# Will this change to a Trainium2 kernel pass its check?

The kernel runs 3 model parts in a row (commandr, nemotron, minicpmd) on the 8 cores of one Trainium2 chip. It is written with Tile and Bass and kept as a source tree under src/, which a build step joins into one file. The check builds it, runs it in the instruction-level simulator with the race detector on, and compares the outputs with a reference. The source before the change passes.

## The change

~~~diff
--- a/src/commandr/layer.py
+++ b/src/commandr/layer.py
@@ -50,15 +50,17 @@
         pass
     buffers.make_out(k, b)
     b.yT = k.arena.get("c.yT", [P, OWN, TOKENS], BF)
-def hand_over(k, b, own, x_next, mean, filler):
+def hand_over(k, b, own, x_next, norm, filler):
     groups = out.first_half(k, b, (0, 1, 2, 3))
     filler.add(out.rest(k, b, (4, 5)))
     def finish(j, r):
         ps = handover.fold(k, 6 + j % 2, b.recv[j], [b.xT[:, j, 0:HALF]])
         k.nc.scalar.copy(out=own[:, j, :], in_=ps[:])
+        r.gather(x_next[:, :, j, :], own[:, j, :])
         k.nc.gpsimd.tensor_copy(out=b.yT[:, j, 0:HALF], in_=own[:, j, :])
-        r.gather(x_next[:, :, j, :], own[:, j, :])
-    with Round(k, [t[:] for t in b.recv] + [x_next[:]], 6) as r:
+        norm.add(own[:, j, :])
+    mine, everyone = norm.rows_buffers()
+    with Round(k, [t[:] for t in b.recv] + [x_next[:], everyone], 7) as r:
         for j, jobs in enumerate(groups):
             for _, begin, end in jobs:
                 begin()
@@ -67,11 +69,11 @@
             r.scatter(b.recv[j][:], b.part0[j][:])
             if j == 1:
                 finish(0, r)
-        filler.fill(2)
+        filler.fill(3)
         finish(1, r)
         filler.fill(4)
         finish(2, r)
-        mean.add([x_next[:, c, j, :] for j in range(2) for c in range(8)])
+        norm.rows()
+        r.gather_rows(everyone, mine)
         filler.fill(6)
-        mean.add([x_next[:, c, 2, :] for c in range(8)])
 
--- a/src/common/consts.py
+++ b/src/common/consts.py
@@ -11,6 +11,8 @@
     def more(self):
         self.ones = self.k.arena.get("k.ones", [P, P], BF)
         self.k.nc.gpsimd.memset(self.ones[:], 1.0)
+        self.ones32 = self.k.arena.get("k.ones32", [P, P], F32)
+        self.k.nc.gpsimd.memset(self.ones32[:], 1.0)
         self.mask = self.causal()
     def column(self, value):
         if value not in self.columns:
--- a/src/common/exchange.py
+++ b/src/common/exchange.py
@@ -16,6 +16,8 @@
         return self.cc.wait_inc(sem, inc, acquire=[dst])
     def gather(self, dst, src):
         return self._send(dst, src, repeat="R p f -> S p R f")
+    def gather_rows(self, dst, src):
+        return self._send(dst, src, repeat="R p f -> S (R p) f")
     def scatter(self, dst, src):
         return self._send(dst, src, rearrange="R p S f -> S p R f")
 
--- a/src/common/norms.py
+++ b/src/common/norms.py
@@ -1,4 +1,4 @@
-from src.common.hw import ACT, ALU, BF, F32, P
+from src.common.hw import ACT, ALU, CORES, F32, P
 def row_stats(k, name, parts, eps):
     nc = k.nc
     chunk = nc.vector.BN_STATS_FMAX
@@ -26,39 +26,44 @@
     k.nc.scalar.activation(out=out, in_=total, func=ACT.Ln, scale=1.0 / width, bias=bias)
     k.nc.scalar.activation(out=out, in_=out, func=ACT.Exp, scale=-0.5)
 class ColumnNorm:
-    def __init__(self, k, tiles, n, banks, tmp):
-        self.k, self.tiles, self.n, self.left = k, tiles, n, tiles
-        self.mean_bank, self.var_bank = banks
-        self.mean, self.rstd = tmp
-        self.total = k.arena.bank("mean", [P, n], F32, self.mean_bank)
-    def add(self, parts):
-        for part in parts:
-            first, self.left = self.left == self.tiles, self.left - 1
-            self.k.nc.tensor.matmul(self.total[:], lhsT=self.k.consts.ones[:], rhs=part, start=first, stop=self.left == 0)
-    def center(self, x, squares, out, width, eps, groups):
-        nc, n = self.k.nc, self.n
-        total = self.k.arena.bank("var", [P, n], F32, self.var_bank)
-        nc.vector.tensor_scalar(out=self.mean, in0=self.total[:], scalar1=1.0 / width, scalar2=None, op0=ALU.mult)
-        for i, g in enumerate(groups):
-            wide, sq = [P, g.stop - g.start, n], squares[i % 2]
-            nc.vector.tensor_tensor(out=out[:, g, :], in0=x[:, g, :], in1=self.mean.unsqueeze(1).to_broadcast(wide), op=ALU.subtract)
-            nc.scalar.activation(out=sq[:], in_=out[:, g, :], func=ACT.Square)
-            yield
-            for t in range(wide[1]):
-                tile = g.start + t
-                self.k.nc.tensor.matmul(total[:], lhsT=self.k.consts.ones[:], rhs=sq[:, t, :], start=tile == 0, stop=tile == self.tiles - 1)
-        power(self.k, self.rstd, total[:], width, eps)
-    def scale(self, out, gain, bias, groups):
-        nc, n = self.k.nc, self.n
-        for g in groups:
-            wide = [P, g.stop - g.start, n]
-            nc.vector.tensor_tensor(out=out[:, g, :], in0=out[:, g, :], in1=self.rstd.unsqueeze(1).to_broadcast(wide), op=ALU.mult)
-            for t in range(g.start, g.stop):
-                part, by, plus = out[:, t, :], gain[:, t : t + 1], bias[:, t : t + 1]
-                if t % 2:
-                    nc.scalar.activation(out=part, in_=part, func=ACT.Identity, scale=by, bias=plus)
-                else:
-                    nc.vector.tensor_scalar(out=part, in0=part, scalar1=by, scalar2=plus, op0=ALU.mult, op1=ALU.add)
+    def __init__(self, k, name, tiles, n, bank):
+        self.k, self.name, self.tiles, self.n, self.done = k, name, tiles, n, 0
+        self.sums = k.arena.bank("sums", [P, 2, n], F32, bank)
+    def add(self, part):
+        k, i = self.k, self.done
+        self.done += 1
+        last = self.done == self.tiles
+        sq = k.arena.get(f"{self.name}.sq", [P, self.n], F32, part=i * self.n * 4)
+        k.nc.scalar.activation(out=sq[:], in_=part, func=ACT.Square)
+        k.nc.tensor.matmul(self.sums[:, 0, :], lhsT=k.consts.ones[:], rhs=part, start=i == 0, stop=False, skip_group_check=True)
+        k.nc.tensor.matmul(self.sums[:, 1, :], lhsT=k.consts.ones32[:], rhs=sq[:], start=False, stop=last, skip_group_check=True)
+    def rows_buffers(self):
+        self.mine = self.k.arena.get(f"{self.name}.mine", [1, 2, self.n], F32)
+        self.all = self.k.arena.get(f"{self.name}.all", [CORES, 2 * self.n], F32)
+        return self.mine[:].rearrange("p a n -> p (a n)"), self.all[:]
+    def rows(self):
+        self.k.nc.vector.tensor_copy(out=self.mine[:], in_=self.sums[0:1, :, :])
+    def finish(self, bank, mean, rstd, width, eps):
+        k, nc = self.k, self.k.nc
+        total = k.arena.bank("stats", [P, 2, self.n], F32, bank)
+        nc.tensor.matmul(total[:].rearrange("p a n -> p (a n)"), lhsT=k.consts.ones32[0:CORES, :], rhs=self.all[:], start=True, stop=True)
+        nc.vector.tensor_scalar(out=mean, in0=total[:, 0, :], scalar1=1.0 / width, scalar2=None, op0=ALU.mult)
+        nc.vector.tensor_tensor(out=rstd, in0=mean, in1=mean, op=ALU.mult)
+        nc.vector.scalar_tensor_tensor(out=rstd, in0=total[:, 1, :], scalar=1.0 / width, in1=rstd, op0=ALU.mult, op1=ALU.subtract)
+        power(k, rstd, rstd, 1, eps)
+def column_scale(k, x, out, mean, rstd, gain, bias, groups):
+    nc = k.nc
+    n = x.shape[2]
+    for g in groups:
+        wide = [P, g.stop - g.start, n]
+        nc.vector.tensor_tensor(out=out[:, g, :], in0=x[:, g, :], in1=mean.unsqueeze(1).to_broadcast(wide), op=ALU.subtract)
+        nc.vector.tensor_tensor(out=out[:, g, :], in0=out[:, g, :], in1=rstd.unsqueeze(1).to_broadcast(wide), op=ALU.mult)
+        for t in range(g.start, g.stop):
+            part, by, plus = out[:, t, :], gain[:, t : t + 1], bias[:, t : t + 1]
+            if t % 2:
+                nc.scalar.activation(out=part, in_=part, func=ACT.Identity, scale=by, bias=plus)
+            else:
+                nc.vector.tensor_scalar(out=part, in0=part, scalar1=by, scalar2=plus, op0=ALU.mult, op1=ALU.add)
 def column_rms_norm(k, x, work, out, rstd, gain, width, eps, bank):
     _, tiles, n = x.shape
     k.nc.scalar.activation(out=work, in_=x, func=ACT.Square)
--- a/src/common/plan.py
+++ b/src/common/plan.py
@@ -11,5 +11,6 @@
     [(f"k.{name}", 2 * P, "start", "end") for name in ("ident", "ones", "mask", "crot", "nrot", "mrot")]
     + [("k.columns", 32 * 4, "start", "end")],
 )
+SHARED["k.ones32"] = (int(11.5 * KB), 4 * P, "start", "end")
 SHARED["ring"] = (RING * KB, (TOP - RING) * KB, "start", "end")
 
--- a/src/nemotron/layer.py
+++ b/src/nemotron/layer.py
@@ -5,9 +5,8 @@
 from src.common.hw import ALU, BF, CORES, F32, P
 from src.common.vectors import Vectors
 from src.nemotron import attention, mlp, qkv
-from src.nemotron.plan import GROUP
 from src.nemotron.config import D, EPS, HEADS, KT, LATE, NEXT, OWN, TOKENS, TT, UT
-GROUPS = [slice(i, i + GROUP) for i in range(0, KT, GROUP)]
+GROUPS = [slice(i, i + 3) for i in range(0, KT, 3)]
 def spread(tile):
     return [tile[:, 0:32], tile[:, 32:64]]
 def constants(k):
@@ -18,16 +17,15 @@
 def turn_constants(k, b, bank):
     b.columns = b.vectors.turn(bank)
     b.cos, b.sin = b.angles.turn(bank)
-def column_norm(k, banks):
-    return norms.ColumnNorm(k, KT, TOKENS, banks, [k.arena.get(f"n.{v}", [P, TOKENS], F32)[:] for v in ("mean", "rstd")])
-def normalize(k, b, x, norm, which, fill):
+def column_norm(k, bank):
+    return norms.ColumnNorm(k, "n", OWN, TOKENS, bank)
+def normalize(k, b, x, norm, which, bank, fill):
     b.h = k.arena.get({"a": "n.h", "m": "n.h2"}[which], [P, KT, TOKENS], BF)
-    squares = [k.arena.get(f"n.sq{i}", [P, GROUP, TOKENS], BF) for i in range(2)]
+    mean, rstd = (k.arena.get(f"n.{v}", [P, TOKENS], F32)[:] for v in ("mean", "rstd"))
+    norm.finish(bank, mean, rstd, D, EPS)
+    fill(2)
     view = x[:].rearrange("p r j t -> p (r j) t")
-    for _ in norm.center(view, squares, b.h, D, EPS, GROUPS):
-        fill(1)
-    fill(1)
-    norm.scale(b.h, b.columns[f"g_{which}"], b.columns[f"b_{which}"], GROUPS)
+    norms.column_scale(k, view, b.h, mean, rstd, b.columns[f"g_{which}"], b.columns[f"b_{which}"], GROUPS)
 def attend(k, b, fill):
     get = k.arena.get
     b.qraw = get("n.qraw", [P, HEADS, TOKENS], BF)
@@ -35,6 +33,7 @@
     b.qT = get("n.qT", [P, HEADS, TOKENS], BF)
     b.kT = get("n.kT", [P, TOKENS], BF)
     b.v = get("n.v", [P, TT, P], BF)
+    b.vraw = get("n.vraw", [P, TOKENS], BF)
     b.pA = get("n.pA", [P, HEADS, P], BF)
     b.pB = get("n.pB", [P, HEADS, TOKENS], BF)
     b.pTA = get("n.pTA", [P, HEADS, TOKENS], BF)
@@ -46,9 +45,10 @@
     qkv.project(k, b, (0, 1, 2))
     fill(2)
     qkv.rotate(k, b, (3, 6, 7))
+    qkv.turn_values(k, b, 2)
     fill(2)
     attention.run(k, b, ((0, 2), (6, 7), 0), lambda: fill(4))
-def middle(k, b, mean, fill):
+def middle(k, b, norm, fill):
     get = k.arena.get
     b.part = [get(f"n.part{j}", [P, CORES, TOKENS], BF) for j in range(OWN)]
     recv = [get(f"n.recv{j}", [P, CORES, TOKENS], BF) for j in range(OWN)]
@@ -59,9 +59,11 @@
     def finish(j, r):
         ps = handover.fold(k, 6 + j % 2, recv[j], [b.own0[:, j, :]])
         k.nc.scalar.copy(out=send[:, j, :], in_=ps[:])
+        r.gather(b.x1[:, :, j, :], send[:, j, :])
         k.nc.vector.tensor_copy(out=b.own1[:, j, :], in_=ps[:])
-        r.gather(b.x1[:, :, j, :], send[:, j, :])
-    with Round(k, [t[:] for t in recv] + [b.x1[:]], 6) as r:
+        norm.add(send[:, j, :])
+    mine, everyone = norm.rows_buffers()
+    with Round(k, [t[:] for t in recv] + [b.x1[:], everyone], 7) as r:
         for j in range(OWN):
             mlp.project(k, b, j, (0, 1, 2, 3), evac)
             r.scatter(recv[j][:], b.part[j][:])
@@ -71,11 +73,9 @@
         finish(1, r)
         fill(2)
         finish(2, r)
-        mean.add([b.x1[:, c, 0, :] for c in range(8)])
-        fill(2)
-        mean.add([b.x1[:, c, 1, :] for c in range(8)])
-        fill(4)
-        mean.add([b.x1[:, c, 2, :] for c in range(8)])
+        norm.rows()
+        r.gather_rows(everyone, mine)
+        fill(5)
 def feed(k, b, between):
     get = k.arena.get
     b.hid = get("n.hid", [P, UT, TOKENS], BF)
--- a/src/nemotron/plan.py
+++ b/src/nemotron/plan.py
@@ -4,7 +4,6 @@
 ROWS = OWN * TOKENS
 WIDE = KT * TOKENS * 2
 PART = CORES * TOKENS * 2
-GROUP = 6
 BUFFERS = {
     **pack(CONST + 6.5, [("n.columns", 4 * KT * 4, "start", "end"), ("n.cos", TOKENS * 2, "start", "end"), ("n.sin", TOKENS * 2, "start", "end")]),
     **pack(
@@ -28,13 +27,21 @@
             ("n.pB", HEADS * TOKENS * 2, "n.norm1", "n.attn"),
             ("n.pTA", HEADS * TOKENS * 2, "n.norm1", "n.attn"),
             ("n.pTB", HEADS * 64 * 2, "n.norm1", "n.attn"),
+            ("n.vraw", TOKENS * 2, "n.norm1", "n.attn"),
             ("n.soft", 64, "n.norm1", "n.attn"),
             ("n.rtmp", 2 * TOKENS * 4, "n.norm1", "n.attn"),
         ],
     ),
     **pack(LOW + 9, [(f"n.part{j}", PART, "n.proj", "n.proj") for j in range(OWN)]),
     **pack(LOW + 18.75, [("n.mixT", HEADS * TOKENS * 2, "n.norm1", "n.proj")]),
-    **pack(LOW + 20, [(f"n.sq{i}", GROUP * TOKENS * 2, "c.hand", "n.norm2") for i in range(2)]),
+    **pack(
+        LOW + 20,
+        [
+            ("n.sq", OWN * TOKENS * 4, "c.hand", "n.norm2"),
+            ("n.mine", 2 * TOKENS * 4, "c.hand", "n.norm2"),
+            ("n.all", 2 * TOKENS * 4, "c.hand", "n.norm2"),
+        ],
+    ),
     **pack(LOW + 27, [("n.x0", WIDE, "c.out0", "n.norm1")]),
     **pack(LOW + 27, [("n.x1", WIDE, "n.qkv", "n.norm2")]),
     **pack(
@@ -60,6 +67,6 @@
     ),
     **pack(LOW + 18.5, [("n.partB", KT * LATE * 2, "n.up", "n.sum")]),
     **pack(LOW + 53.25, [("n.recvB", KT * LATE * 2, "n.sum", "n.sum")]),
-    **pack(LOW + 39, [(f"n.all{t}", CORES * OWN * P * 2, "n.write", "n.write") for t in range(TT)]),
+    **pack(LOW + 39, [(f"n.out{t}", CORES * OWN * P * 2, "n.write", "n.write") for t in range(TT)]),
 }
 
--- a/src/nemotron/qkv.py
+++ b/src/nemotron/qkv.py
@@ -1,5 +1,5 @@
 from src.common import rope
-from src.common.hw import F32, P
+from src.common.hw import BF, F32, P
 from src.nemotron.config import HEADS, KT, TOKENS, TT
 HALF = KT // 2
 def weight(k, part, kt, cols):
@@ -8,28 +8,26 @@
     nc = k.nc
     low = k.arena.bank("nq", [P, 2, TOKENS], F32, banks[0])
     high = k.arena.bank("nqk", [P, 2, TOKENS], F32, banks[1])
-    val = k.arena.bank("nv", [P, TT, P], F32, banks[2])
-    jobs = [(low, 0, "q", 0), (low, 1, "q", 1), (high, 0, "q", 2), (high, 1, "k", 0)]
+    val = k.arena.bank("nv", [P, TOKENS], F32, banks[2])
+    jobs = [(low[:, 0, :], "q", 0), (low[:, 1, :], "q", 1), (high[:, 0, :], "k", 0), (high[:, 1, :], "q", 2), (val[:], "v", 0)]
     for kt in range(KT):
-        begin, end = kt == 0, kt == KT - 1
-        for ps, i, part, g in jobs:
+        for i, (ps, part, g) in enumerate(jobs):
             nc.tensor.matmul(
-                ps[:, i, :], lhsT=weight(k, part, kt, slice(g * P, (g + 1) * P)), rhs=b.h[:, kt, :],
-                start=begin and i == 0, stop=end and i == 1, skip_group_check=True,
-            )
-        for t in range(TT):
-            rows = min(P, TOKENS - t * P)
-            nc.tensor.matmul(
-                val[0:rows, t, :], lhsT=b.h[:, kt, t * P : t * P + rows], rhs=weight(k, "v", kt, slice(0, P)),
-                start=begin and t == 0, stop=end and t == TT - 1, skip_group_check=True,
+                ps, lhsT=weight(k, part, kt, slice(g * P, (g + 1) * P)), rhs=b.h[:, kt, :],
+                start=kt == 0 and i % 2 == 0, stop=kt == KT - 1 and i != 0 and i != 2, skip_group_check=True,
             )
     k.stream.free(*(f"n.{part}.{i}" for part in "qkv" for i in (0, HALF)))
+    nc.vector.tensor_copy(out=b.kraw[:], in_=high[:, 0, :])
+    nc.scalar.copy(out=b.vraw[:], in_=val[:])
+    nc.vector.tensor_copy(out=b.qraw[:, 2, :], in_=high[:, 1, :])
     nc.scalar.copy(out=b.qraw[:, 0:2, :], in_=low[:])
-    nc.vector.tensor_copy(out=b.kraw[:], in_=high[:, 1, :])
-    nc.vector.tensor_copy(out=b.qraw[:, 2, :], in_=high[:, 0, :])
+def turn_values(k, b, bank):
+    ps = k.arena.bank("nvflip", [P, TT, P], BF, bank)
     for t in range(TT):
         rows = min(P, TOKENS - t * P)
-        nc.scalar.copy(out=b.v[0:rows, t, :], in_=val[0:rows, t, :])
+        k.nc.tensor.transpose(out=ps[0:rows, t, :], in_=b.vraw[:, t * P : t * P + rows], identity=k.consts.ident[:])
+    k.nc.scalar.copy(out=b.v[:, 0, :], in_=ps[:, 0, :])
+    k.nc.scalar.copy(out=b.v[0 : TOKENS - P, 1, :], in_=ps[0 : TOKENS - P, 1, :])
 def rotate(k, b, banks):
     turn = k.consts.nrot
     rope.rotate(k, b.kT[:].unsqueeze(1), b.kraw[:].unsqueeze(1), turn, b.cos[:], b.sin[:], banks[0], b.rtmp[:, 0:1, :])
--- a/src/nemotron/write.py
+++ b/src/nemotron/write.py
@@ -19,7 +19,7 @@
         ps = transpose.blocks(k, "nflip", bank, [b.yT[:, j, t * P : t * P + rows] for j in range(OWN)], rows)
         k.nc.scalar.copy(out=b.ynat[0:rows, t, :, :], in_=ps[:])
 def send(k, b):
-    b.full = [k.arena.get(f"n.all{t}", [P, CORES, OWN * P], BF) for t in range(TT)]
+    b.full = [k.arena.get(f"n.out{t}", [P, CORES, OWN * P], BF) for t in range(TT)]
     root.send(k, [(b.full[t][:], b.ynat[:, t, :, :].rearrange("p j d -> p (j d)")) for t in range(TT)])
 def save(k, b, out, t):
     rows = min(P, TOKENS - t * P)
--- a/src/schedule.py
+++ b/src/schedule.py
@@ -65,15 +65,15 @@
         norms.tables(k)
         n.own0 = k.arena.get("n.own0", [P, OWN, TOKENS], BF)
         n.x0 = k.arena.get("n.x0", [P, CORES, OWN, TOKENS], BF)
-        mean = nemotron.column_norm(k, (0, 1))
-        commandr.hand_over(k, c, n.own0, n.x0, mean, filler)
-        nemotron.normalize(k, n, n.x0, mean, "a", fill)
+        norm = nemotron.column_norm(k, 0)
+        commandr.hand_over(k, c, n.own0, n.x0, norm, filler)
+        nemotron.normalize(k, n, n.x0, norm, "a", 1, fill)
         nemotron.attend(k, n, fill)
-        mean = nemotron.column_norm(k, (2, 3))
-        nemotron.middle(k, n, mean, fill)
+        norm = nemotron.column_norm(k, 2)
+        nemotron.middle(k, n, norm, fill)
         filler.drain()
         c_write.scatter(k, c)
-        nemotron.normalize(k, n, n.x1, mean, "m", fill)
+        nemotron.normalize(k, n, n.x1, norm, "m", 3, fill)
         filler.add(c_write.sums(k, c, (6, 7)) + c_write.flips(k, c, (4, 5)))
         def send():
             filler.drain()
~~~

## Review

The diff adds a seventh transfer, gather_rows, in src/common/exchange.py. This read asks how Round counts semaphores and sends, and how it waits for remote data.

~~~text
$ cat -n src/common/exchange.py | sed -n '1,60p'
1	from src.common.hw import GROUP
2	class Round:
3	    def __init__(self, k, outs, sends):
4	        self.k, self.used = k, 0
5	        self.guard = k.tc.collective(replica_groups=GROUP, shared_outs=list(outs), sems=sends)
6	    def __enter__(self):
7	        self.cc = self.guard.__enter__()
8	        return self
9	    def __exit__(self, *error):
10	        assert error[0] or self.used == len(self.cc.sems)
11	        return self.guard.__exit__(*error)
12	    def _send(self, dst, src, **form):
13	        sem = self.cc.sems[self.used]
14	        self.used += 1
15	        inc = self.cc.remote_dma_broadcast_einops(dst, src, remote_sem=sem, **form)
16	        return self.cc.wait_inc(sem, inc, acquire=[dst])
17	    def gather(self, dst, src):
18	        return self._send(dst, src, repeat="R p f -> S p R f")
19	    def scatter(self, dst, src):
20	        return self._send(dst, src, rearrange="R p S f -> S p R f")
~~~

Round takes one semaphore per send and asserts at exit that the count equals the number used; each send waits on its own semaphore with the destination acquired. The diff's ColumnNorm.add passes part=i*n*4 to arena.get. This read asks how the arena places a part and a bank.

~~~text
$ cat -n src/common/arena.py | sed -n '1,75p'
1	from src.common.hw import BANK, KB, width
2	from src.common.stages import INDEX
3	SBUF_BYTES = 207 * KB
4	BANKS = 8
5	def check(plan):
6	    rows = sorted(plan.items(), key=lambda row: row[1][0])
7	    for i, (name, (at, size, first, last)) in enumerate(rows):
8	        assert at % 32 == 0 and 0 <= at and at + size <= SBUF_BYTES, (name, at, size)
9	        assert INDEX[first] <= INDEX[last], name
10	        for other, (at2, _, first2, last2) in rows[i + 1 :]:
11	            if at2 >= at + size:
12	                break
13	            apart = INDEX[last] < INDEX[first2] or INDEX[last2] < INDEX[first]
14	            assert apart, f"{name} and {other} share bytes while both live"
15	class Arena:
16	    def __init__(self, tc, stack, plan):
17	        check(plan)
18	        self.plan = plan
19	        self.taken = set()
20	        self.sbuf = stack.enter_context(tc.sbuf_pool(name="arena", bufs=1))
21	        self.psum = stack.enter_context(tc.psum_pool(name="banks", bufs=1))
22	        self.count = 0
23	    def unique(self, name):
24	        self.count += 1
25	        return f"{name.replace('.', '_')}_{self.count}"
26	    def get(self, name, shape, dtype, part=0):
27	        at, size, _, _ = self.plan[name]
28	        need = width(dtype)
29	        for n in shape[1:]:
30	            need *= n
31	        assert part + need <= size, (name, shape, part + need, size)
32	        return self.at(name, shape, dtype, at + part)
33	    def at(self, name, shape, dtype, offset):
34	        label = self.unique(name)
35	        return self.sbuf.tile(list(shape), dtype, name=label, tag=label, offset=offset)
36	    def bank(self, name, shape, dtype, bank):
37	        need = width(dtype)
38	        for n in shape[1:]:
39	            need *= n
40	        assert bank * BANK + need <= BANKS * BANK, (name, bank, need)
41	        label = self.unique(name)
42	        return self.psum.tile(list(shape), dtype, name=label, tag=label, offset=bank * BANK)
~~~

In src/nemotron/plan.py the diff replaces the two n.sq rows by one and adds n.mine, n.all and n.vraw. This read asks at which offsets and until which phase their neighbours lie.

~~~text
$ cat -n src/nemotron/plan.py | sed -n '1,66p'
1	from src.common.hw import CORES, P
2	from src.common.plan import CONST, LOW, pack
3	from src.nemotron.config import HEADS, KT, LATE, NEXT, OWN, TOKENS, TT, UT
4	ROWS = OWN * TOKENS
5	WIDE = KT * TOKENS * 2
6	PART = CORES * TOKENS * 2
7	GROUP = 6
8	BUFFERS = {
9	    **pack(CONST + 6.5, [("n.columns", 4 * KT * 4, "start", "end"), ("n.cos", TOKENS * 2, "start", "end"), ("n.sin", TOKENS * 2, "start", "end")]),
10	    **pack(
11	        LOW + 65,
12	        [("n.rows", P * 2, "start", "c.ffn")]
13	        + [(f"n.{part}.table", TT * 32 * 2, "start", "c.ffn") for part in ("cos", "sin")]
14	        + [(f"n.{part}.wide", TT * P * 2, "start", "c.ffn") for part in ("cos", "sin")],
15	    ),
16	    **pack(LOW, [("n.h", WIDE, "c.out1", "n.qkv")]),
17	    **pack(LOW, [(f"n.recv{j}", PART, "n.attn", "n.proj") for j in range(OWN)]),
18	    **pack(LOW, [("n.h2", WIDE, "n.norm2", "n.up")]),
19	    **pack(
20	        LOW + 9,
21	        [
22	            ("n.qraw", HEADS * TOKENS * 2, "n.norm1", "n.attn"),
23	            ("n.kraw", TOKENS * 2, "n.norm1", "n.attn"),
24	            ("n.qT", HEADS * TOKENS * 2, "n.norm1", "n.attn"),
25	            ("n.kT", TOKENS * 2, "n.norm1", "n.attn"),
26	            ("n.v", TT * P * 2, "n.norm1", "n.attn"),
27	            ("n.pA", HEADS * P * 2, "n.norm1", "n.attn"),
28	            ("n.pB", HEADS * TOKENS * 2, "n.norm1", "n.attn"),
29	            ("n.pTA", HEADS * TOKENS * 2, "n.norm1", "n.attn"),
30	            ("n.pTB", HEADS * 64 * 2, "n.norm1", "n.attn"),
31	            ("n.soft", 64, "n.norm1", "n.attn"),
32	            ("n.rtmp", 2 * TOKENS * 4, "n.norm1", "n.attn"),
33	        ],
34	    ),
35	    **pack(LOW + 9, [(f"n.part{j}", PART, "n.proj", "n.proj") for j in range(OWN)]),
36	    **pack(LOW + 18.75, [("n.mixT", HEADS * TOKENS * 2, "n.norm1", "n.proj")]),
37	    **pack(LOW + 20, [(f"n.sq{i}", GROUP * TOKENS * 2, "c.hand", "n.norm2") for i in range(2)]),
38	    **pack(LOW + 27, [("n.x0", WIDE, "c.out0", "n.norm1")]),
39	    **pack(LOW + 27, [("n.x1", WIDE, "n.qkv", "n.norm2")]),
40	    **pack(
41	        LOW + 68.5,
42	        [
43	            ("n.own0", ROWS * 2, "c.out0", "n.proj"),
44	            ("n.mean", TOKENS * 4, "c.out0", "n.norm2"),
45	            ("n.rstd", TOKENS * 4, "c.out0", "n.norm2"),
46	            ("n.send", ROWS * 2, "c.out0", "n.norm2"),
47	            ("n.own1", ROWS * 4, "c.out0", "n.sum"),
48	        ],
49	    ),
50	    **pack(
51	        LOW + 9,
52	        [
53	            ("n.hid", UT * TOKENS * 2, "n.up", "n.down"),
54	            ("n.partA", KT * NEXT * 2, "n.up", "n.hand"),
55	            ("n.recvA", KT * NEXT * 2, "n.up", "n.hand"),
56	            ("n.yT", ROWS * 2, "n.up", "n.write"),
57	            ("n.next", OWN * NEXT * 2, "n.up", "n.hand"),
58	            ("n.ynat", TT * OWN * P * 2, "n.sum", "n.write"),
59	        ],
60	    ),
61	    **pack(LOW + 18.5, [("n.partB", KT * LATE * 2, "n.up", "n.sum")]),
62	    **pack(LOW + 53.25, [("n.recvB", KT * LATE * 2, "n.sum", "n.sum")]),
63	    **pack(LOW + 39, [(f"n.all{t}", CORES * OWN * P * 2, "n.write", "n.write") for t in range(TT)]),
64	}
~~~

The two files showed that check in src/common/arena.py asserts on plan rows that share bytes in common stages, but banks carry no plan at all; in the diff n.sq, n.mine and n.all sit from LOW+20. This listing asks how TOKENS, OWN, HEADS and the plan rows with their offsets are set.

~~~text
$ grep -rnE '(^ *\*\*pack|^(LOW|CONST|RING|TOP|KB|BANK|P|F32|BF|CORES|GROUP|TOKENS|OWN|HEADS|KT|TT|INDEX|STAGES|NAMES)\b.*=|^def pack|^def width|, P =|"start", "end"|"c\.(out0|out1|hand|ffn)", )' src
src/nemotron/config.py:3:TOKENS = 192
src/nemotron/config.py:4:TT = 2
src/nemotron/config.py:6:KT = D // P
src/nemotron/config.py:7:OWN = KT // CORES
src/nemotron/config.py:8:HEADS = 3
src/nemotron/plan.py:7:GROUP = 6
src/nemotron/plan.py:9:    **pack(CONST + 6.5, [("n.columns", 4 * KT * 4, "start", "end"), ("n.cos", TOKENS * 2, "start", "end"), ("n.sin", TOKENS * 2, "start", "end")]),
src/nemotron/plan.py:10:    **pack(
src/nemotron/plan.py:16:    **pack(LOW, [("n.h", WIDE, "c.out1", "n.qkv")]),
src/nemotron/plan.py:17:    **pack(LOW, [(f"n.recv{j}", PART, "n.attn", "n.proj") for j in range(OWN)]),
src/nemotron/plan.py:18:    **pack(LOW, [("n.h2", WIDE, "n.norm2", "n.up")]),
src/nemotron/plan.py:19:    **pack(
src/nemotron/plan.py:35:    **pack(LOW + 9, [(f"n.part{j}", PART, "n.proj", "n.proj") for j in range(OWN)]),
src/nemotron/plan.py:36:    **pack(LOW + 18.75, [("n.mixT", HEADS * TOKENS * 2, "n.norm1", "n.proj")]),
src/nemotron/plan.py:37:    **pack(LOW + 20, [(f"n.sq{i}", GROUP * TOKENS * 2, "c.hand", "n.norm2") for i in range(2)]),
src/nemotron/plan.py:38:    **pack(LOW + 27, [("n.x0", WIDE, "c.out0", "n.norm1")]),
src/nemotron/plan.py:39:    **pack(LOW + 27, [("n.x1", WIDE, "n.qkv", "n.norm2")]),
src/nemotron/plan.py:40:    **pack(
src/nemotron/plan.py:43:            ("n.own0", ROWS * 2, "c.out0", "n.proj"),
src/nemotron/plan.py:44:            ("n.mean", TOKENS * 4, "c.out0", "n.norm2"),
src/nemotron/plan.py:45:            ("n.rstd", TOKENS * 4, "c.out0", "n.norm2"),
src/nemotron/plan.py:46:            ("n.send", ROWS * 2, "c.out0", "n.norm2"),
src/nemotron/plan.py:47:            ("n.own1", ROWS * 4, "c.out0", "n.sum"),
src/nemotron/plan.py:50:    **pack(
src/nemotron/plan.py:61:    **pack(LOW + 18.5, [("n.partB", KT * LATE * 2, "n.up", "n.sum")]),
src/nemotron/plan.py:62:    **pack(LOW + 53.25, [("n.recvB", KT * LATE * 2, "n.sum", "n.sum")]),
src/nemotron/plan.py:63:    **pack(LOW + 39, [(f"n.all{t}", CORES * OWN * P * 2, "n.write", "n.write") for t in range(TT)]),
src/commandr/config.py:4:TOKENS = 384
src/commandr/config.py:5:TT = TOKENS // P
src/commandr/config.py:7:KT = D // P
src/commandr/config.py:8:HEADS = 4
src/commandr/config.py:14:OWN = 4
src/commandr/plan.py:6:    **pack(
src/commandr/plan.py:9:            ("c.columns", KT * 4, "start", "end"),
src/commandr/plan.py:10:            ("c.cos", TOKENS * 2, "start", "end"),
src/commandr/plan.py:11:            ("c.sin", TOKENS * 2, "start", "end"),
src/commandr/plan.py:15:    **pack(LOW, [("c.hT", KT * TOKENS * 2, "start", "c.ffn")]),
src/commandr/plan.py:16:    **pack(LOW, [(f"c.part0{j}", PART, "c.out0", "c.hand") for j in range(3)] + [(f"c.recv0{j}", PART, "c.out0", "c.hand") for j in range(3)]),
src/commandr/plan.py:17:    **pack(
src/commandr/plan.py:36:    **pack(LOW + 36, [("c.part1", 3 * PART, "c.out0", "c.sum")]),
(76 lines in all)
~~~

The arena and plan results left bank sharing open; the diff places sums in bank 0 and 2 and stats in bank 1 and 3, while out.first_half, out.rest and filler jobs run between. This read asks which banks src/commandr/out.py uses.

~~~text
$ cat -n src/commandr/out.py | sed -n '1,60p'
1	from src.commandr.config import BLOCKS, FT, HALF, HEADS, TOKENS
2	from src.common import gemm
3	from src.common.evac import Evacuator
4	from src.common.hw import CORES, F32, P
5	TILE_US = 1.1
6	def operands(k, b, tile, tokens):
7	    c, o = next((c, tile * P - c) for c, cols in BLOCKS if c <= tile * P < c + cols)
8	    w_o, w_down = k.stream[f"c.o.{c}"], k.stream[f"c.down.{c}"]
9	    pairs = [(w_o[:, g, o : o + P], b.mixT[:, g, tokens]) for g in range(HEADS)]
10	    return pairs + [(w_down[:, f, o : o + P], b.hidT[:, f, tokens]) for f in range(FT)]
11	def pair(k, b, parts, out, bank, evac, after=None):
12	    box = []
13	    def job(i):
14	        def start():
15	            if not i:
16	                box.append(k.arena.bank("out", [P, len(parts), HALF], F32, bank))
17	            gemm.accumulate(k, box[0][:, i, :], operands(k, b, *parts[i]))
18	            if i and after:
19	                after()
20	        return TILE_US, start, (lambda: evac.copy(out, box[0][:])) if i else None
21	    return [job(i) for i in range(2)]
22	def first_half(k, b, banks):
23	    evac = Evacuator(k)
24	    tokens = slice(0, HALF)
25	    res = []
26	    for j in range(3):
27	        jobs = []
28	        for i, core in enumerate(range(0, CORES, 2)):
29	            parts = [(core * 3 + j, tokens), ((core + 1) * 3 + j, tokens)]
30	            jobs += pair(k, b, parts, b.part0[j][:, core : core + 2, :], banks[i % len(banks)], evac)
31	        res.append(jobs)
32	    return res
33	def rest(k, b, banks):
34	    evac = Evacuator(k)
35	    free = lambda c: lambda: k.stream.free(f"c.o.{c}", f"c.down.{c}")
36	    jobs = []
37	    halves = [slice(0, HALF), slice(HALF, TOKENS)]
38	    part1 = b.part1[:].rearrange("p s j t -> p (s j) t")
39	    for t in range(0, 24, 2):
40	        after = free((t + 1) // 3 * 384 if t % 6 == 4 else t // 3 * 384) if t % 6 else None
41	        jobs += pair(k, b, [(t, halves[1]), (t + 1, halves[1])], part1[:, t : t + 2, :], banks[t // 2 % 2], evac, after)
42	    for core in range(CORES):
43	        after = free(3072 + core // 4 * 512) if core % 4 == 3 else None
44	        out = b.part3[:, core, :].rearrange("p (a t) -> p a t", a=2)
45	        jobs += pair(k, b, [(24 + core, half) for half in halves], out, banks[core % 2], evac, after)
46	    return jobs
~~~

The earlier results left the order of stages and of filler work open. The diff's hunk in src/schedule.py passes banks 0, 1, 2 and 3. This read asks what the filler holds in each phase and which banks its jobs are given.

~~~text
$ cat -n src/schedule.py | sed -n '20,98p'
20	from src.minicpmd.config import SEQ
21	from src.minicpmd.plan import BUFFERS as MINICPMD
22	from src.nemotron import layer as nemotron
23	from src.nemotron import loads as n_loads
24	from src.nemotron import mlp as n_mlp
25	from src.nemotron import write as n_write
26	from src.nemotron.config import EPS, NEXT, OWN, TOKENS
27	from src.nemotron.config import TT as N_TT
28	from src.nemotron.plan import BUFFERS as NEMOTRON
29	def setup(tc, ins, outs, stack):
30	    k = SimpleNamespace(tc=tc, nc=tc.nc, ins=ins, outs=outs)
31	    k.root = tc.nc.sync.partition_id() < 1
32	    k.arena = Arena(tc, stack, {**SHARED, **COMMANDR, **NEMOTRON, **MINICPMD})
33	    at, size, _, _ = k.arena.plan["ring"]
34	    k.stream = Stream(k, at, size)
35	    stack.enter_context(tc.manual_schedule())
36	    k.consts = Consts(k, (EPS, M_EPS))
37	    return k
38	def run(tc, ins, outs):
39	    with ExitStack() as stack:
40	        k = setup(tc, ins, outs, stack)
41	        filler = Filler()
42	        fill = filler.fill
43	        norms.tables(k)
44	        head = c_loads.start(k)
45	        k.stream.push(head[:2])
46	        c = commandr.start(k)
47	        k.stream.push(head[2:])
48	        n, m = nemotron.constants(k), minicpmd.constants(k)
49	        c.angles.widen()
50	        k.consts.more()
51	        k.consts.crot = k.consts.selection("crot", P, rope.interleaved)
52	        k.stream.push(c_loads.ffn(k) + c_loads.out(k))
53	        k.stream.push(n_loads.qkv(k) + n_loads.proj(k) + n_loads.up(k) + n_loads.down(k))
54	        caches = [m_loads.cache(k, s) for s in range(SEQ)]
55	        k.stream.push(m_loads.queries(k) + caches[0] + caches[1] + m_loads.mix(k) + caches[2] + caches[3] + m_loads.ffn(k))
56	        k.pid = k.nc.gpsimd.partition_id()
57	        n.angles.widen()
58	        k.consts.nrot = k.consts.selection("nrot", P, rope.halves(32))
59	        m.turn = turn.make(k, m.tables)
60	        commandr.project(k, c)
61	        def constants():
62	            nemotron.turn_constants(k, n, 5)
63	            minicpmd.turn_constants(k, m, 4)
64	        commandr.feed(k, c, constants)
65	        norms.tables(k)
66	        n.own0 = k.arena.get("n.own0", [P, OWN, TOKENS], BF)
67	        n.x0 = k.arena.get("n.x0", [P, CORES, OWN, TOKENS], BF)
68	        mean = nemotron.column_norm(k, (0, 1))
69	        commandr.hand_over(k, c, n.own0, n.x0, mean, filler)
70	        nemotron.normalize(k, n, n.x0, mean, "a", fill)
71	        nemotron.attend(k, n, fill)
72	        mean = nemotron.column_norm(k, (2, 3))
73	        nemotron.middle(k, n, mean, fill)
74	        filler.drain()
75	        c_write.scatter(k, c)
76	        nemotron.normalize(k, n, n.x1, mean, "m", fill)
77	        filler.add(c_write.sums(k, c, (6, 7)) + c_write.flips(k, c, (4, 5)))
78	        def send():
79	            filler.drain()
80	            c_write.send(k, c)
81	        def save():
82	            for tt in range(TT):
83	                c_write.save(k, c, outs[0], tt)
84	            minicpmd.prepare(k, m)
85	            filler.add(queries.absorb_weights(k, m, 6))
86	            filler.add(n_mlp.down_rest(k, n, (6, 7)))
87	        nemotron.feed(k, n, send)
88	        m.x = k.arena.get("m.x", [P, CORES, OWN * NEXT], BF)
89	        nemotron.hand_over(k, n, m.x[:], save, fill)
90	        fill(6)
91	        def turn_cache(s):
92	            if s == 0:
93	                fill(3)
94	                filler.settle()
95	            if s < SEQ:
96	                for job in cache.flips(k, s, (6, 7)):
97	                    job[1]()
98	                    job[2]()
~~~

first_half cycles its pairs over the banks it is handed, and each pair takes a new bank tile when it starts; hand_over still passes it 0 to 3, while the diff puts sums in bank 0. This read asks whether finish(0) comes before the last group's starts.

~~~text
$ cat -n src/commandr/layer.py | sed -n '45,80p'
45	        next(chunks)
46	    b.xT = k.arena.get("c.xT", [P, OWN, TOKENS], BF)
47	    residual.flip(k, b.xcol, b.xT, 4)
48	    between()
49	    for _ in chunks:
50	        pass
51	    buffers.make_out(k, b)
52	    b.yT = k.arena.get("c.yT", [P, OWN, TOKENS], BF)
53	def hand_over(k, b, own, x_next, mean, filler):
54	    groups = out.first_half(k, b, (0, 1, 2, 3))
55	    filler.add(out.rest(k, b, (4, 5)))
56	    def finish(j, r):
57	        ps = handover.fold(k, 6 + j % 2, b.recv[j], [b.xT[:, j, 0:HALF]])
58	        k.nc.scalar.copy(out=own[:, j, :], in_=ps[:])
59	        k.nc.gpsimd.tensor_copy(out=b.yT[:, j, 0:HALF], in_=own[:, j, :])
60	        r.gather(x_next[:, :, j, :], own[:, j, :])
61	    with Round(k, [t[:] for t in b.recv] + [x_next[:]], 6) as r:
62	        for j, jobs in enumerate(groups):
63	            for _, begin, end in jobs:
64	                begin()
65	                if end:
66	                    end()
67	            r.scatter(b.recv[j][:], b.part0[j][:])
68	            if j == 1:
69	                finish(0, r)
70	        filler.fill(2)
71	        finish(1, r)
72	        filler.fill(4)
73	        finish(2, r)
74	        mean.add([x_next[:, c, j, :] for j in range(2) for c in range(8)])
75	        filler.fill(6)
76	        mean.add([x_next[:, c, 2, :] for c in range(8)])
~~~

The schedule result gave bank 2 to the second norm in the diff. The diff's middle calls mlp.project(k, b, j, (0, 1, 2, 3), evac); this read asks which bank each matmul of src/nemotron/mlp.py takes and how it rotates them.

~~~text
$ cat -n src/nemotron/mlp.py | sed -n '1,50p'
1	from src.common import gemm
2	from src.common.evac import Evacuator
3	from src.common.hw import ALU, CORES, F32, P
4	from src.nemotron.config import D, HEADS, KT, LATE, NEXT, OWN, TOKENS, UT
5	from src.nemotron.loads import OUT_COLS, UP_COLS
6	def up(k, b, banks, between):
7	    half = KT // 2
8	    def pairs(m):
9	        c, o = m * P // UP_COLS * UP_COLS, m * P % UP_COLS
10	        return [(k.stream[f"n.up.{c}.{kt // half * half}"][:, kt % half, o : o + P], b.h[:, kt, :]) for kt in range(KT)]
11	    def evacuate(ps, two):
12	        out = b.hid[:, two[0] : two[0] + len(two), :]
13	        k.nc.vector.tensor_scalar(out=out, in0=ps[:], scalar1=0.0, scalar2=None, op0=ALU.max)
14	        k.nc.vector.tensor_tensor(out=out, in0=out, in1=out, op=ALU.mult)
15	        for c in {m * P // UP_COLS * UP_COLS for m in two if (m + 1) * P % UP_COLS == 0}:
16	            k.stream.free(*(f"n.up.{c}.{i}" for i in (0, half)))
17	        if two[-1] == 3:
18	            between()
19	    gemm.rows_of_tiles(k, "nup", range(UT), TOKENS, banks, pairs, evacuate)
20	def operands(k, name, tile, moving):
21	    c, o = tile * P // OUT_COLS * OUT_COLS, tile * P % OUT_COLS
22	    w = k.stream[f"n.{name}.{c}"]
23	    return [(w[:, i, o : o + P], x) for i, x in enumerate(moving)]
24	def project(k, b, j, banks, evac):
25	    moving = [b.mixT[:, g, :] for g in range(HEADS)]
26	    for i, core in enumerate(range(0, CORES, 2)):
27	        ps = k.arena.bank("nproj", [P, 2, TOKENS], F32, banks[i % len(banks)])
28	        for s in range(2):
29	            gemm.accumulate(k, ps[:, s, :], operands(k, "o", (core + s) * 3 + j, moving))
30	        evac.copy(b.part[j][:, core : core + 2, :], ps[:])
31	    if j == OWN - 1:
32	        k.stream.free(*(f"n.o.{c}" for c in range(0, D, OUT_COLS)))
33	def down_first(k, b, banks):
34	    moving = [b.hid[:, f, 0:NEXT] for f in range(UT)]
35	    half = KT // 2
36	    evac = Evacuator(k)
37	    for i in range(2):
38	        ps = k.arena.bank("ndown", [P, half, NEXT], F32, banks[i])
39	        for t in range(half):
40	            gemm.accumulate(k, ps[:, t, :], operands(k, "down", i * half + t, moving))
41	        evac.copy(b.partA[:, i * half : (i + 1) * half, :], ps[:])
42	def down_rest(k, b, banks):
43	    moving = [b.hid[:, f, NEXT:TOKENS] for f in range(UT)]
44	    evac = Evacuator(k)
45	    def job(core, j, box):
46	        def start():
47	            if not j:
48	                box.append(k.arena.bank("ndown", [P, OWN, LATE], F32, banks[core % len(banks)]))
49	            gemm.accumulate(k, box[0][:, j, :], operands(k, "down", core * OWN + j, moving))
50	            if j == OWN - 1:
~~~

arena.bank passes an explicit offset and a unique tag to psum.tile, so two tiles can name one bank. This listing asks where the documents describe overlapping tiles, released tiles and reads of a slot since given to another tile.

~~~text
$ grep -rnE 'overlap|released|stale|use.after|evict|reuse' docs
(library or docs, not printed)
~~~

Lines 62 to 69 place finish(0) after group 1 and before group 2, and group 2 starts in bank 0, the bank of sums; mlp.py line 27 cycles similarly over bank 2. docs/SKILL.md line 167 names tile offsets. This grep asks where overlapping offset tiles are defined.

~~~text
$ grep -rnE '(offset=|same bytes|share.{0,20}bytes|overlap).{0,200}(tile|pool)|(tile|pool).{0,200}(same bytes|overlapping tile|overlap.{0,30}offset|overwritten|reads? .{0,20}unwritten)' lib/concourse
(nothing)
~~~

No line in lib/concourse matched, so the rule for an old tile read after another tile took its bytes is still unshown. docs/SKILL.md line 167 points to offset tiles; this grep asks which of its lines states what Tile does with such accesses.

~~~text
$ grep -rnE 'offset=N|`?offset`?.{0,120}(released?|overlap|bytes|slot)|manual_schedule.{0,200}(cycle|deadlock|order|refus)|other tile|another tile|TileRelease|tile_release' docs/SKILL.md
(library or docs, not printed)
~~~

docs/SKILL.md line 167 links explicit offsets with tiles never live together but does not show what follows when they are. This search asks, over docs and not just SKILL.md, what Tile does when a tile is used after a tile at the same offset was written.

~~~text
$ grep -rnE '(pool\.tile|\.tile\().{0,60}offset|explicit offset|offset=.{0,200}(tiles|first write|release)|manual_schedule.{0,100}(deadlock|cycle|program order)' docs
(library or docs, not printed)
~~~

docs/trainium-docs/programming-models/02-tile.md line 48 showed that overlapping offset tiles are allowed and that the first write of a later tile waits for tiles written earlier; the printed line was cut before saying which of their uses count. Does the check report the live sums tile as a cycle of waits, or a read of lost bytes?

## Verdict

1. The change adds each own part to sums inside finish. sums is bank 0 in hand_over and bank 2 in middle. Before, src/commandr/layer.py lines 74 to 76 wrote the total after the three groups had run.
2. Now finish(0) writes sums at j == 1 (lines 68 to 69). Group 2 then starts. In src/commandr/out.py lines 22 to 31 its four pairs take banks 0, 1, 2, 3, and line 16 makes a new tile in bank 0. finish(1), finish(2) and norm.rows() still use sums afterwards.
3. src/common/arena.py lines 36 to 42 place banks by offset and check only the total size, so nothing refuses the sharing there. The Tile page says that the first write of an overlapping tile waits for tiles written earlier. The later sums matmuls stand behind group 2, whose first bank 0 matmul likely waits for the last use of sums: a cycle of waits. If earlier accesses alone counted, it would be a bad read instead; the cut line leaves that open.
4. src/nemotron/mlp.py line 27 likewise cycles over banks 0 to 3, so bank 2 would likely be hit in middle too; its finish order was not fully read.
5. Round's seven sends match three scatters, three gathers and gather_rows (exchange.py lines 9 to 16), so the count is closed. Neighbours of n.all from other plans and k.ones32 stay open, although check in src/common/arena.py asserts on plan rows that share bytes while both live. They weigh less.

Forecast: deadlock.

## The check

~~~text
tile_stack_commandr_nemotron_minicpmd.py: 51 modules, 1969 lines
E   concourse.bass_interp.DeadlockException: Deadlock detected!
E   Tile n_v_12_223_2524 (needed by I-9258, InstRemoteWaitInc from src/common/stream.py:29) is waiting for a slot of tag 'n_v_12_223' (without tag= or offset=, a tile's tag is its name) of pool 'arena' (bufs=1); live tiles on the bytes of that tag's free slots: c_o_0_109_1304.
E   Tile out_215_2361 (needed by I-2362, InstMatmult from src/common/gemm.py:5) is waiting for a slot of tag 'out_215' (without tag= or offset=, a tile's tag is its name) of pool 'banks' (bufs=1); live tiles on the bytes of that tag's free slots: sums_202_2141.
E   If tiles on the same bytes must be live at the same time, give one of them other bytes, for example with offset= or a larger ring window.
Core 0 deadlocked waiting for tile slot n_v_12_223_2524 (space=SB, bytes=393216, tag=Some("n_v_12_223_arena_97")) in I-9258
Core 0 deadlocked waiting for tile slot out_215_2361 (space=PSUM, bytes=262144, tag=Some("out_215_banks_100")) in I-2362
(cores stuck: [0]; every core's waits and its program are in check.log)
1 failed
~~~

## Finding the cause

The check answered the question: the build stops in a cycle, out_215 waits on the bytes of sums_202. This read follows the diff into src/nemotron/layer.py and asks when middle calls finish between the project groups, and with which banks.

~~~text
$ cat -n src/nemotron/layer.py | sed -n '30,98p'
30	    get = k.arena.get
31	    b.qraw = get("n.qraw", [P, HEADS, TOKENS], BF)
32	    b.kraw = get("n.kraw", [P, TOKENS], BF)
33	    b.qT = get("n.qT", [P, HEADS, TOKENS], BF)
34	    b.kT = get("n.kT", [P, TOKENS], BF)
35	    b.v = get("n.v", [P, TT, P], BF)
36	    b.vraw = get("n.vraw", [P, TOKENS], BF)
37	    b.pA = get("n.pA", [P, HEADS, P], BF)
38	    b.pB = get("n.pB", [P, HEADS, TOKENS], BF)
39	    b.pTA = get("n.pTA", [P, HEADS, TOKENS], BF)
40	    b.pTB = get("n.pTB", [P, HEADS, TOKENS - P], BF)
41	    b.rtmp = get("n.rtmp", [P, 2, TOKENS], F32)
42	    soft = get("n.soft", [P, 2, 2, HEADS], F32)
43	    b.soft = soft[:].rearrange("p u a h -> p u a h")
44	    b.mixT = get("n.mixT", [P, HEADS, TOKENS], BF)
45	    qkv.project(k, b, (0, 1, 2))
46	    fill(2)
47	    qkv.rotate(k, b, (3, 6, 7))
48	    qkv.turn_values(k, b, 2)
49	    fill(2)
50	    attention.run(k, b, ((0, 2), (6, 7), 0), lambda: fill(4))
51	def middle(k, b, norm, fill):
52	    get = k.arena.get
53	    b.part = [get(f"n.part{j}", [P, CORES, TOKENS], BF) for j in range(OWN)]
54	    recv = [get(f"n.recv{j}", [P, CORES, TOKENS], BF) for j in range(OWN)]
55	    b.own1 = get("n.own1", [P, OWN, TOKENS], F32)
56	    send = get("n.send", [P, OWN, TOKENS], BF)
57	    b.x1 = get("n.x1", [P, CORES, OWN, TOKENS], BF)
58	    evac = Evacuator(k)
59	    def finish(j, r):
60	        ps = handover.fold(k, 6 + j % 2, recv[j], [b.own0[:, j, :]])
61	        k.nc.scalar.copy(out=send[:, j, :], in_=ps[:])
62	        r.gather(b.x1[:, :, j, :], send[:, j, :])
63	        k.nc.vector.tensor_copy(out=b.own1[:, j, :], in_=ps[:])
64	        norm.add(send[:, j, :])
65	    mine, everyone = norm.rows_buffers()
66	    with Round(k, [t[:] for t in recv] + [b.x1[:], everyone], 7) as r:
67	        for j in range(OWN):
68	            mlp.project(k, b, j, (0, 1, 2, 3), evac)
69	            r.scatter(recv[j][:], b.part[j][:])
70	        fill(2)
71	        finish(0, r)
72	        fill(2)
73	        finish(1, r)
74	        fill(2)
75	        finish(2, r)
76	        norm.rows()
77	        r.gather_rows(everyone, mine)
78	        fill(5)
79	def feed(k, b, between):
80	    get = k.arena.get
81	    b.hid = get("n.hid", [P, UT, TOKENS], BF)
82	    b.partA = get("n.partA", [P, KT, NEXT], BF)
83	    b.partB = get("n.partB", [P, CORES, OWN, LATE], BF)
84	    b.yT = get("n.yT", [P, OWN, TOKENS], BF)
85	    mlp.up(k, b, (0, 1, 2, 3), between)
86	    mlp.down_first(k, b, (0, 1))
87	def hand_over(k, b, x_next, first, fill):
88	    recv = k.arena.get("n.recvA", [P, CORES, OWN * NEXT], BF)
89	    b.next = k.arena.get("n.next", [P, OWN, NEXT], BF)
90	    with Round(k, [recv[:], x_next], 2) as r:
91	        r.scatter(recv[:], b.partA[:].rearrange("p (s j) t -> p s (j t)", s=CORES))
92	        first()
93	        fill(5)
94	        ps = handover.fold(k, 4, recv)
95	        k.nc.vector.tensor_tensor(out=b.next[:], in0=ps[:].rearrange("p (j t) -> p j t", t=NEXT), in1=b.own1[:, :, 0:NEXT], op=ALU.add)
96	        r.gather(x_next, b.next[:].rearrange("p j t -> p (j t)"))
97	    k.nc.gpsimd.tensor_copy(out=b.yT[:, :, 0:NEXT], in_=b.next[:])
~~~

The output names the tile out_215 in pool banks, needed by an InstMatmult from src/common/gemm.py:5. This grep asks which call sites in src hand bank numbers to the pool, so that a patch of the two rotations meets no other user of banks 0 and 2.

~~~text
$ grep -rnE 'arena\.bank\(|first_half\(|mlp\.project\(|attention\.run\(|handover\.fold\(|column_norm\(|normalize\(' src
src/nemotron/layer.py:20:def column_norm(k, bank):
src/nemotron/layer.py:22:def normalize(k, b, x, norm, which, bank, fill):
src/nemotron/layer.py:50:    attention.run(k, b, ((0, 2), (6, 7), 0), lambda: fill(4))
src/nemotron/layer.py:60:        ps = handover.fold(k, 6 + j % 2, recv[j], [b.own0[:, j, :]])
src/nemotron/layer.py:68:            mlp.project(k, b, j, (0, 1, 2, 3), evac)
src/nemotron/layer.py:94:        ps = handover.fold(k, 4, recv)
src/nemotron/mlp.py:27:        ps = k.arena.bank("nproj", [P, 2, TOKENS], F32, banks[i % len(banks)])
src/nemotron/mlp.py:38:        ps = k.arena.bank("ndown", [P, half, NEXT], F32, banks[i])
src/nemotron/mlp.py:48:                box.append(k.arena.bank("ndown", [P, OWN, LATE], F32, banks[core % len(banks)]))
src/nemotron/attention.py:10:        s = k.arena.bank("nscores", [P, len(heads), seen], F32, bank + i // 2)
src/nemotron/attention.py:35:    up = k.arena.bank("nflip", [P, HEADS, TOKENS], BF, flip_banks[0])
src/nemotron/attention.py:36:    low = k.arena.bank("nflip", [P, HEADS, LAST], BF, flip_banks[1])
src/nemotron/attention.py:46:        m = k.arena.bank("nmix", [P, n, TOKENS], F32, mix_bank + i // 2)
src/nemotron/qkv.py:9:    low = k.arena.bank("nq", [P, 2, TOKENS], F32, banks[0])
src/nemotron/qkv.py:10:    high = k.arena.bank("nqk", [P, 2, TOKENS], F32, banks[1])
src/nemotron/qkv.py:11:    val = k.arena.bank("nv", [P, TOKENS], F32, banks[2])
src/nemotron/qkv.py:25:    ps = k.arena.bank("nvflip", [P, TT, P], BF, bank)
src/nemotron/write.py:12:        ps = handover.fold(k, banks[j % len(banks)], b.recvB[:, :, j, :])
src/schedule.py:68:        norm = nemotron.column_norm(k, 0)
src/schedule.py:70:        nemotron.normalize(k, n, n.x0, norm, "a", 1, fill)
src/schedule.py:72:        norm = nemotron.column_norm(k, 2)
src/schedule.py:76:        nemotron.normalize(k, n, n.x1, norm, "m", 3, fill)
src/commandr/norm.py:5:def normalize(k, tt, x):
src/commandr/layer.py:18:    norm.normalize(k, 0, prompt[0])
src/commandr/layer.py:32:            norm.normalize(k, tt + 1, prompt[tt + 1])
src/commandr/layer.py:54:    groups = out.first_half(k, b, (0, 1, 2, 3))
src/commandr/layer.py:57:        ps = handover.fold(k, 6 + j % 2, b.recv[j], [b.xT[:, j, 0:HALF]])
src/commandr/ffn.py:10:            ps = k.arena.bank(part, [P, TOKENS], F32, bank)
src/commandr/qkv.py:8:        self.q = k.arena.bank("q", [P, HEADS, P], F32, banks[0])
src/commandr/qkv.py:9:        self.kv = k.arena.bank("kv", [P, 2, P], F32, banks[1])
src/commandr/out.py:16:                box.append(k.arena.bank("out", [P, len(parts), HALF], F32, bank))
src/commandr/out.py:22:def first_half(k, b, banks):
src/commandr/write.py:18:        start = lambda i=i, recv=recv, x=x, box=box: box.append(handover.fold(k, banks[i % len(banks)], recv, [x]))
src/common/transpose.py:4:    out = k.arena.bank(name, [rows, len(sources), cols], BF, bank)
src/common/handover.py:4:    out = k.arena.bank("fold", [P, n], F32, bank)
src/common/gemm.py:9:        out = k.arena.bank(name, [P, len(two), n], F32, banks[step % len(banks)])
src/common/rope.py:33:            ps = k.arena.bank("angle", [P, tiles, P], BF, bank)
src/common/rope.py:44:    turned = k.arena.bank("turned", [P, heads, n], F32, bank)
src/common/vectors.py:16:        ps = k.arena.bank("vectors", [P, self.rows], BF, bank)
src/common/softmax.py:5:    s = k.arena.bank("scores", [P, seen], F32, bank)
(61 lines in all)
~~~

Lines 66 to 75 show that middle runs all three project groups before finish(0), so its banks need no change; column_norm takes bank 0 for hand_over at src/schedule.py line 68. Does taking bank 0 out of the first_half rotation clear the cycle, and does the rest of the change then pass?

The message names out_215 waiting for a slot in pool banks while sums_202 is live on those bytes. src/schedule.py line 68 puts sums in bank 0. src/commandr/layer.py runs groups 0 and 1, then finish(0), where the line norm.add(own[:, j, :]), added by the change, writes sums. Group 2 follows and its first pair takes banks[0], again bank 0 (src/commandr/out.py lines 16 and 28 to 30). That tile waits for sums to be released, yet finish(1), finish(2) and norm.rows() use sums later in program order, so neither side moves. The wait of n_v_12_223 for c_o_0_109 is likely a consequence: c.o blocks are freed by the rest jobs in out.py, which cannot run.

~~~diff
--- a/src/commandr/layer.py
+++ b/src/commandr/layer.py
@@ -51,7 +51,7 @@
     buffers.make_out(k, b)
     b.yT = k.arena.get("c.yT", [P, OWN, TOKENS], BF)
 def hand_over(k, b, own, x_next, norm, filler):
-    groups = out.first_half(k, b, (0, 1, 2, 3))
+    groups = out.first_half(k, b, (1, 2, 3))
     filler.add(out.rest(k, b, (4, 5)))
     def finish(j, r):
         ps = handover.fold(k, 6 + j % 2, b.recv[j], [b.xT[:, j, 0:HALF]])
~~~

The build should get past out_215, since group 2 no longer takes bank 0, and the weight slot wait should go with it. The kernel likely passes, because middle adds to sums after its last project group; the less examined risk is the remaining new tile placement.

~~~text
tile_stack_commandr_nemotron_minicpmd.py: 51 modules, 1969 lines
Relative error of output 0 in the simulator: 4.578e-03
Relative error of output 1 in the simulator: 8.330e-03
Relative error of output 2 in the simulator: 8.889e-03
1 passed
~~~

## Why

The change makes finish(0) in src/commandr/layer.py call norm.add, which writes sums in PSUM bank 0 after group 1 of first_half. Group 2 then opens its first out tile in bank 0 as well, while finish(1), finish(2) and norm.rows() still use sums later in the program. Tile's scheduler stopped the build: out_215 waited for a slot whose bytes the live sums_202 held. With first_half on banks 1, 2 and 3 and nothing else altered, the check passed. The second wait, n_v_12_223 on c_o_0_109, also went away; the runs do not show separately how it arose. In these versions, a column-sum tile sharing a bank with the product groups held where its first matmul followed the last group, and failed where a group opened a tile there between its first and last use.

Read before the verdict: src/common/exchange.py:1-60, src/common/arena.py:1-75, src/nemotron/plan.py:1-66, src/commandr/out.py:1-60, src/schedule.py:20-98, src/commandr/layer.py:45-80, src/nemotron/mlp.py:1-50.
